# Will this change to a Trainium2 kernel pass its check?

The kernel runs 3 model parts in a row (switch, bloom560, glmedge) on the 8 cores of one Trainium2 chip. It is written with Tile and Bass and kept as a source tree under src/, which a build step joins into one file. The check builds it, runs it in the instruction-level simulator with the race detector on, and compares the outputs with a reference. The source before the change passes.

## The change

~~~diff
--- a/src/schedule.py
+++ b/src/schedule.py
@@ -70,10 +70,11 @@
     env.enter("sw.attn")
     t["v"] = env.sb("sw_v")
     v = sw_qkv.values(env, t)
-    sw_attend.attend(env, t, [lambda: (q(), v[0]()), lambda: (q_b(), v[1](), q_a()), v[2], busiest.by_core])
+    sw_attend.attend(env, t, [lambda: (q(), v[0]()), lambda: (q_b(), v[1]()), v[2], q_a])
     sw_attend.swap(env, t)
     env.enter("sw.proj")
     sw_inputs.share_b(env, t)
+    busiest.by_core()
     busiest.rounds()
     sw_project.add_own(env, t)
     keep_warm(env, 2, "low")
--- a/src/switch/plan.py
+++ b/src/switch/plan.py
@@ -9,7 +9,7 @@
     *(Slot(f"sw_ht{n}", (4, KD, 128), "sw.norm", "sw.attn") for n in range(2)),
     Slot("sw_raw_w", (KD, 192), "sw.norm", "sw.qkv", bufs=3),
     Slot("sw_ga", (KD,), "sw.norm", "sw.qkv"),
-    Slot("sw_wq", (KD, 128), "sw.norm", "sw.qkv"),
+    Slot("sw_wq", (KD, 128), "sw.norm", "sw.attn"),
     Slot("sw_wk", (KD, 128), "sw.norm", "sw.qkv"),
     Slot("sw_wv", (KD, 128), "sw.norm", "sw.attn"),
     Slot("sw_bias_a", (BIAS_A + 64,), "sw.norm", "sw.attn"),
--- a/src/switch/qkv.py
+++ b/src/switch/qkv.py
@@ -75,5 +75,5 @@
             accumulate(env, banks[j // 4][:, j % 4, :], ((t["ht"][j // 4][:, j % 4, k, :], t["wv"][:, k, :]) for k in range(KD)))
     def copy(n):
         evacuate(env, t["v"][:, 4 * n:4 * n + 4, :], banks[n][:], "act")
-    return [lambda: products(0, 1), lambda: (products(2, 3), copy(0), products(4)), lambda: (products(5, 6, 7), copy(1))]
+    return [lambda: products(0, 1), lambda: (products(2, 3), copy(0)), lambda: (products(4, 5, 6, 7), copy(1))]
 
~~~

## Review

The change moves q_a within sw.attn and busiest.by_core from sw.attn to sw.proj, lengthens the life of sw_wq and shifts one product in the values. What does src/schedule.py issue before, inside and after the attention phase, and what are q, q_a and q_b there?

~~~text
$ cat -n src/schedule.py | sed -n '1,80p'
1	from src.bloom import attend as bl_attend
2	from src.bloom import inputs as bl_inputs
3	from src.bloom import mlp as bl_mlp
4	from src.bloom import norm as bl_norm
5	from src.bloom import output as bl_output
6	from src.bloom import project as bl_project
7	from src.bloom import qkv as bl_qkv
8	from src.bloom.plan import BL_SLOTS
9	from src.common.env import Env
10	from src.common.linear import keep_warm, spread
11	from src.common.plan import COMMON_SLOTS, attention_slots
12	from src.common.vectors import LATE
13	from src.glm import down as gl_down
14	from src.glm import hidden as gl_hidden
15	from src.glm import inputs as gl_inputs
16	from src.glm import output as gl_output
17	from src.glm import prep as gl_prep
18	from src.glm.plan import GL_SLOTS
19	from src.switch import attend as sw_attend
20	from src.switch import combine as sw_combine
21	from src.switch import inputs as sw_inputs
22	from src.switch import project as sw_project
23	from src.switch import qkv as sw_qkv
24	from src.switch import route as sw_route
25	from src.switch.config import BIAS_A, BIAS_B
26	from src.switch.plan import SW_SLOTS
27	ORDER = ["sw.norm", "sw.qkv", "sw.attn", "sw.proj", "sw.combine", "bl.norm", "bl.qkv", "bl.attn", "bl.proj", "bl.hot",
28	         "bl.cold", "gl.hidden", "gl.down", "bl.last", "gl.out"]
29	def run(tc, ins, outs):
30	    slots = COMMON_SLOTS + SW_SLOTS + BL_SLOTS + GL_SLOTS + attention_slots("sw") + attention_slots("bl")
31	    env = Env(tc, ins, outs, slots, ORDER, sw_inputs.SW_LOADS + bl_inputs.BL_LOADS + gl_inputs.GL_LOADS)
32	    with tc.manual_schedule():
33	        switch(env)
34	        bloom(env)
35	        glm(env)
36	    env.close()
37	def switch(env):
38	    t, b = env.t, env.b
39	    env.enter("sw.norm")
40	    env.find_core()
41	    sw_inputs.load_gain(env, t)
42	    sw_attend.open_swap(env, t)
43	    env.consts.first()
44	    sw_inputs.load_tokens(env, t)
45	    sw_inputs.load_weights(env, t, "qk")
46	    sw_inputs.load_gates(env, t)
47	    sent = sw_qkv.norm(env, t)
48	    sw_inputs.load_weights(env, t, "v", sent)
49	    sw_inputs.load_tables(env, t, sent)
50	    sw_qkv.gained_weights(env, t, "qk", env.nc.vector)
51	    busiest = sw_route.Busiest(env, t)
52	    busiest.masks()
53	    t["gm"] = env.sb("sw_gm")
54	    spread(env, t["gm"], t["gm_row"], ("act", "act"))
55	    sw_inputs.load_own(env, t, sw_qkv.first_half(env, t))
56	    late = env.vec.load(LATE, "v_late_rows")
57	    env.w.open("start")
58	    env.consts.rest()
59	    sw_attend.prepare(env, t)
60	    sw_qkv.gained_weights(env, t, "v", env.nc.gpsimd)
61	    sw_inputs.spread_table(env.nc.gpsimd, t["bias_b"], BIAS_B)
62	    bl_inputs.clear_folded(env, b)
63	    bl_inputs.load_norm(env, b)
64	    env.enter("sw.qkv")
65	    q, q_b, q_a = sw_qkv.second_half(env, t, lambda: sw_inputs.spread_table(env.nc.vector, t["bias_a"], BIAS_A))
66	    bl_inputs.load_slope(env, b)
67	    env.w.small_loads()
68	    env.consts.orders()
69	    sw_inputs.share_wo(env, t)
70	    env.enter("sw.attn")
71	    t["v"] = env.sb("sw_v")
72	    v = sw_qkv.values(env, t)
73	    sw_attend.attend(env, t, [lambda: (q(), v[0]()), lambda: (q_b(), v[1](), q_a()), v[2], busiest.by_core])
74	    sw_attend.swap(env, t)
75	    env.enter("sw.proj")
76	    sw_inputs.share_b(env, t)
77	    busiest.rounds()
78	    sw_project.add_own(env, t)
79	    keep_warm(env, 2, "low")
80	    sw_route.load_most(env, t)
~~~

In the old code q_a ran in the second hook after v[1], and busiest.by_core in the fourth; now q_a is the fourth hook and by_core follows share_b. What do q, q_b, q_a and values in src/switch/qkv.py read and write?

~~~text
$ cat -n src/switch/qkv.py | sed -n '1,80p'
1	import concourse.bass as bass
2	from src.common.kinds import ALU, F32, P, bcast
3	from src.common.linear import accumulate, evacuate, keep_warm
4	from src.common.norms import inverse_root, sum_squares
5	from src.common.transpose import transpose_blocks
6	from src.switch.config import D, EPS, KD
7	def norm(env, t):
8	    nc, scales, scaled, flipped = env.nc, {}, {}, {}
9	    def squares(g):
10	        ss = scales[g] = env.sb("sw_ss")
11	        for i in (0, 1):
12	            sum_squares(env, ss[:, i:i + 1], t["x"][2 * g + i][:], env.sb("sw_sq")[:], on="act" if i else "dve")
13	    def scale(i):
14	        xs = scaled[i] = env.sb("sw_xs")
15	        nc.vector.tensor_scalar(out=xs[:], in0=t["x"][i][:], scalar1=scales[i // 2][:, i % 2:i % 2 + 1], scalar2=None, op0=ALU.mult)
16	    def flip(i):
17	        flipped[i] = transpose_blocks(env, "low" if i % 2 else "mid", scaled.pop(i), KD, step=KD)
18	    def copy(i):
19	        tiles = t["ht"][i // 2][:].rearrange("p (a two) k t -> p a two (k t)", two=2)
20	        return nc.vector.tensor_copy(out=tiles[:, i % 2, bass.ds(env.half, 1), :], in_=flipped.pop(i)[:].rearrange("p k t -> p (k t)").unsqueeze(1))
21	    def tile(i):
22	        return lambda rank: t["ht"][i // 2][:, i % 2 * 2 + rank % 2, :, :].rearrange("p k t -> p (k t)")
23	    keep_warm(env, 12, "half")
24	    squares(0)
25	    inverse_root(env, scales[0][:], scales[0][:], 1.0 / D, EPS)
26	    squares(1)
27	    scale(0), scale(1)
28	    flip(0), flip(1)
29	    inverse_root(env, scales[1][:], scales[1][:], 1.0 / D, EPS)
30	    copy(0), scale(2), copy(1)
31	    keep_warm(env, 2, "half")
32	    scale(3)
33	    flip(2), flip(3)
34	    copy(2)
35	    last = copy(3)
36	    t["swap"].run(*(t["swap"].to_peer(tile(i), tile(i), t["ht"][i // 2][:, :, :, :]) for i in range(4)))
37	    keep_warm(env, 6, "half")
38	    return last
39	def gained_weights(env, t, names, on):
40	    ga = bcast(t["g_a"][:], 64)
41	    for name in names:
42	        raw = t["raw_" + name]
43	        w = t["w" + name] = env.sb("sw_w" + name)
44	        on.tensor_tensor(out=w[:, :, 0:64], in0=raw[:, :, bass.ds(env.half * 64, 64)], in1=ga, op=ALU.mult)
45	        on.tensor_tensor(out=w[:, :, 64:128], in0=raw[:, :, 128:192], in1=ga, op=ALU.mult)
46	def backwards(ap):
47	    return ap.rearrange("p (n t) -> p n t", t=P)[:, :, ::-1]
48	def product(env, t, name, n, bank):
49	    return accumulate(env, bank.rearrange("p (i t) -> p i t", i=4), (
50	        (t["w" + name][:, k, :], t["ht"][n][:, :, k, :]) for k in range(KD)))[0]
51	def first_half(env, t):
52	    t["q_ps"], t["k_ps"] = env.ps("lows", [P, 1024], F32), [env.ps("half", [P, 512], F32) for _ in range(2)]
53	    first = product(env, t, "q", 0, t["q_ps"][:, 0:512])
54	    product(env, t, "k", 0, t["k_ps"][0][:])
55	    return first
56	def second_half(env, t, beside):
57	    t["k"] = [env.sb(f"sw_k{n}") for n in range(2)]
58	    tiles = t["q_ps"][:].rearrange("p (n t) -> p n t", t=P)
59	    def copy_q(n, on):
60	        evacuate(env, backwards(t["q"][n][0:64, :]), tiles[0:64, n * 4:n * 4 + 4], on, scale=0.125)
61	    def copy_b():
62	        evacuate(env, backwards(t["qb"][64:128, :]), tiles[64:128, bass.ds(env.half * 4, 4), :], "dve", scale=0.125)
63	    copy_q(0, "dve")
64	    beside()
65	    evacuate(env, t["k"][0][:], t["k_ps"][0][:], "act")
66	    product(env, t, "k", 1, t["k_ps"][1][:])
67	    evacuate(env, t["k"][1][:], t["k_ps"][1][:], "act")
68	    return lambda: product(env, t, "q", 1, t["q_ps"][:, 512:1024]), copy_b, lambda: copy_q(1, "act")
69	def values(env, t):
70	    banks = {}
71	    def products(*tiles):
72	        for j in tiles:
73	            if j % 4 == 0:
74	                banks[j // 4] = env.ps("mid", [P, 4, P], F32)
75	            accumulate(env, banks[j // 4][:, j % 4, :], ((t["ht"][j // 4][:, j % 4, k, :], t["wv"][:, k, :]) for k in range(KD)))
76	    def copy(n):
77	        evacuate(env, t["v"][:, 4 * n:4 * n + 4, :], banks[n][:], "act")
78	    return [lambda: products(0, 1), lambda: (products(2, 3), copy(0), products(4)), lambda: (products(5, 6, 7), copy(1))]
~~~

In src/switch/attend.py, which heads or halves of q does each step read?

~~~text
$ cat -n src/switch/attend.py | sed -n '1,80p'
1	import concourse.bass as bass
2	from src.common.attention import Group, Pipeline, Step, Unit
3	from src.common.exchange import RING, Link
4	from src.common.kinds import P
5	from src.common.linear import evacuate
6	def open_swap(env, t):
7	    t["mix_in"], t["ht"], t["wo"] = env.sb("sw_mix_in"), *([env.sb(f"sw_{name}{n}") for n in range(2)] for name in ("ht", "wo"))
8	    t["swap"] = Link(env, [t["mix_in"][:], *(tile[:, :, :, :] for tile in (*t["ht"], t["wo"][1]))], RING)
9	def prepare(env, t):
10	    t["mix_t"] = env.sb("sw_mix_t")
11	    t["q"], t["qb"] = [env.sb(f"sw_q{n}") for n in range(2)], env.sb("sw_qb")
12	    for n in range(2):
13	        env.nc.gpsimd.memset(t["q"][n][64:128, :], 0.0)
14	    env.nc.gpsimd.memset(t["qb"][0:64, :], 0.0)
15	    env.nc.gpsimd.memset(t["mix_t"][64:128, :, :], 0.0)
16	ORDER = [(0, i) for i in range(3)] + [(1, i) for i in range(4)] + [(0, i) for i in range(3, 8)]
17	def attend(env, t, extra):
18	    nc = env.nc
19	    mix_t = t["mix_t"]
20	    def flip(head, i):
21	        part, at = slice(head * 64, head * 64 + 64), 0 if i == 7 else i % 4
22	        def end(bank, mix, first, last):
23	            nc.tensor.matmul(bank[part, at, :], lhsT=mix[:, 0:64], rhs=env.consts.mirror[:], start=first, stop=last,
24	                             skip_group_check=True)
25	        return end
26	    def head_a(first, last, on):
27	        def end(bank):
28	            evacuate(env, mix_t[0:64, first:last + 1, :], bank[0:64, :, :], on)
29	        return end
30	    def head_b(bank):
31	        nc.vector.tensor_copy(out=mix_t[64:128, bass.ds(env.half * 4, 4), :], in_=bank[64:128, :, :])
32	        t["marks"] = [send(env, t, 1)]
33	    def unit(head, i):
34	        part, place = slice(head * 64, head * 64 + 64), slice(i % 4 * P, (i % 4 + 1) * P)
35	        q, bias, first = ((t["q"][i // 4], t["bias_a"], 896), (t["qb"], t["bias_b"], 384))[head]
36	        return Unit(q[:, place], lambda n, w: t["k"][n][:, 0:w], lambda j: t["v"][:, j, part],
37	                    bias[:, first - P * i:first - P * i + 1024], 1024, copy={6: "dve", 7: "apart"}.get(i, "turns"))
38	    groups = [Group({"A": (4, [head_a(0, 3, "act")]), "B": (4, [head_b])}), Group({"A": (3, [head_a(4, 6, "act")])}, "wide"),
39	              Group({"A": (1, [head_a(7, 7, "dve")])})]
40	    steps = [Step([unit(head, i)], flip(head, i), groups[(i >= 4) + (i == 7)], "AB"[head], "wide" if i == 7 else "low")
41	             for head, i in ORDER]
42	    Pipeline(env, "sw", steps).run(extra, 12, [
43	        ("values", 9), ("copy", 10, "dve"), ("invert", 10), ("scale", 9),
44	        ("flip", 11), ("copy", 11, "act"), ("finish", 7), ("invert", 11), ("copy", 11, "dve"), ("values", 10), ("scale", 10),
45	        ("end", 8), ("end", 9), ("values", 11), ("scale", 11), ("end", 10), ("finish", 10), ("end", 11), ("finish", 11)])
46	def send(env, t, head):
47	    part = slice(head * 64, head * 64 + 64)
48	    return t["swap"].broadcast(t["mix_in"][part, :, :], t["mix_t"][part, :, :], "rearrange", "R p S t -> S p R t")
49	def swap(env, t):
50	    for mark in (*t["marks"], send(env, t, 0)):
51	        mark()
52	    t["swap"].close()
~~~

The orders give steps 8 to 11 to head 0 with i from 4 to 7, reading q[1], which copy_q(1) writes in q_a; qb and v have their own hooks. The hook positions are to be found in the pipeline body of src/common/attention.py. Which banks do scores and values take there?

~~~text
$ cat -n src/common/attention.py | sed -n '1,80p'
1	from dataclasses import dataclass
2	from typing import Any, Callable
3	from src.common.kinds import ACT, ALU, BF16, F32, P, bcast
4	HEAD = 64
5	@dataclass
6	class Unit:
7	    q: Any
8	    k: Callable
9	    v: Callable
10	    bias: Any
11	    width: int
12	    place: int = 0
13	    copy: str = "turns"
14	class Group:
15	    def __init__(self, parts: dict, bank="low"):
16	        self.parts, self.bank, self.ps, self.count = parts, bank, None, dict.fromkeys(parts, 0)
17	class Step:
18	    def __init__(self, units, flip: Callable, group: Group, part="", bank="low"):
19	        self.units, self.flip, self.group, self.part, self.bank = units, flip, group, part, bank
20	        self.out = self.total = self.inv = None
21	class Pipeline:
22	    def __init__(self, env, layer, steps):
23	        self.env, self.nc, self.layer, self.steps = env, env.nc, layer, steps
24	        self.units = [(step, unit) for step in steps for unit in step.units]
25	        self.s_ps, self.p, self.t_ps, self.pt = {}, {}, {}, {}
26	    def sb(self, name):
27	        return self.env.sb(f"{self.layer}_at_{name}")
28	    def scores(self, i):
29	        if i == len(self.units):
30	            return
31	        unit = self.units[i][1]
32	        ps = self.s_ps[i] = self.env.ps("wide", [P, 1024], F32)
33	        if unit.width < 640 and i > len(self.units) // 2:
34	            self.nc.tensor.matmul(ps[:, 0:256], lhsT=self.env.consts.ident[:], rhs=self.env.consts.warm[:, 0:256],
35	                                  start=True, stop=True)
36	        for n in range(0, unit.width, 512):
37	            w = min(512, unit.width - n)
38	            mm = self.nc.tensor.matmul(ps[:, n:n + w], lhsT=unit.q, rhs=unit.k(n // 512, w), start=True, stop=True)
39	            if i == n == 0:
40	                self.env.w.open(f"{self.layer}.attn", mm)
41	    def softmax(self, i):
42	        step, unit = self.units[i]
43	        w, s, top = unit.width, self.sb("s"), self.sb("top")
44	        self.nc.vector.tensor_tensor_reduce(out=s[:, :w], in0=self.s_ps.pop(i)[:, :w], in1=unit.bias, scale=-1.0,
45	                                            scalar=3.0e38, op0=ALU.add, op1=ALU.min, accum_out=top[:])
46	        if step.total is None:
47	            step.total = self.sb("sum")
48	        p = self.p[i] = self.sb("p")
49	        self.nc.scalar.activation(out=p[:, :w], in_=s[:, :w], func=ACT.Exp, bias=top[:], scale=-1.0,
50	                                  accum_out=step.total[:, unit.place:unit.place + 1])
51	    def tiles(self, i):
52	        unit = self.units[i][1]
53	        tiles = unit.width // P
54	        return tiles, tiles if tiles < 4 or unit.copy == "dve" else (tiles + 1) // 2
55	    def flip(self, i):
56	        p, apart, (tiles, cut) = self.p.pop(i), self.units[i][1].copy == "apart", self.tiles(i)
57	        for on in ("act", "dve"):
58	            if on == "act" or apart:
59	                ps = self.env.ps("mid", [P, 8, P], BF16)
60	            self.t_ps[i, on] = ps
61	        for j in (*range(cut, tiles), *range(cut)) if apart else range(tiles):
62	            self.nc.tensor.transpose(self.t_ps[i, "dve" if j < cut else "act"][:, j, :], p[:, j * P:(j + 1) * P],
63	                                     self.env.consts.ident[:])
64	    def copy(self, i, on):
65	        (tiles, cut), ps = self.tiles(i), self.t_ps[i, on]
66	        if on == "dve":
67	            pt = self.pt[i, on] = self.sb("ptd" if cut <= 4 else "pt")
68	            self.nc.vector.tensor_copy(out=pt[:, :cut, :], in_=ps[:, :cut, :])
69	        elif cut < tiles:
70	            pt = self.pt[i, on] = self.sb("pta")
71	            self.nc.scalar.copy(out=pt[:, :tiles - cut, :], in_=ps[:, cut:tiles, :])
72	    def values(self, i):
73	        step, unit = self.units[i]
74	        if step.out is None:
75	            step.out = self.env.ps(step.bank, [P, len(step.units), HEAD], F32)
76	        tiles, cut = self.tiles(i)
77	        for j in range(tiles):
78	            pt = self.pt[i, "dve"][:, j, :] if j < cut else self.pt[i, "act"][:, j - cut, :]
79	            self.nc.tensor.matmul(step.out[:, unit.place, :], lhsT=pt, rhs=unit.v(j), start=j == 0, stop=j == tiles - 1)
80	    def last_of_step(self, i):
~~~

The schedule moved by_core from the fourth hook to after share_b. Where in src/ are by_core, its slot and the rounds defined and used?

~~~text
$ grep -rnE 'by_core|Busiest|rounds|share_b|share_wo|"lows"|"mid"' src
src/bloom/norm.py:33:    flipped = [turn_blocks(env, bank, xh[:, k:NEW], KQ // 2, KQ, env.consts.natural) for bank, k in (("mid", 0), ("low", KQ // 2))]
src/bloom/norm.py:44:    flipped = [transpose_blocks(env, bank, xh[:, half * 512:(half + 1) * 512], KD // 2) for half, bank in ((0, "mid"), (1, "low"))]
src/bloom/mlp.py:12:    bank = env.ps("low" if b["turn"] % 2 else "mid", [P, 2, HALF], F32)
src/bloom/project.py:14:    b["proj_ps"] = [env.ps(bank, [P, part.stop - part.start], F32) for bank, part in zip(("mid", "low", "mid"), PIECES)]
src/bloom/qkv.py:26:        self.vs = [env.ps("mid", [P, 4, P], F32) for _ in range(2)]
src/switch/experts.py:19:RING = ["mid", "low", "mid", "low"]
src/switch/experts.py:74:    banks = [env.ps(bank, [P, D // 2], F32) for bank in ("mid", "low")]
src/switch/inputs.py:47:def share_wo(env, t):
src/switch/inputs.py:51:def share_b(env, t):
src/switch/route.py:4:class Busiest:
src/switch/route.py:7:        for n in ("mask", "each", "most", "by_core", "rounds", "mown", "pos"):
src/switch/route.py:16:    def by_core(self):
src/switch/route.py:17:        nc, t, ps = self.nc, self.t, self.env.ps("mid", [P, 2, EXPERTS], F32)
src/switch/route.py:21:        nc.vector.tensor_copy(out=t["by_core"][:, 0:1], in_=t["most"][:, 0:1])
src/switch/route.py:23:    def rounds(self):
src/switch/route.py:24:        nc, t, row = self.nc, self.t, self.env.ps("mid", [P, P], F32)
src/switch/route.py:25:        nc.tensor.matmul(row[0:1, :], lhsT=t["by_core"][:, 0:1], rhs=self.env.consts.ident[:], start=True, stop=True)
src/switch/route.py:27:        nc.vector.tensor_copy(out=t["rounds"][0:1, :], in_=t["most"][0:1, 1:2])
src/switch/route.py:29:    t["most_here"] = env.nc.values_load(t["rounds"][0:1, 0:1], min_val=0, max_val=P)
src/switch/project.py:7:    t["proj_ps"] = [env.ps(bank, [P, THIRD], F32) for bank in ("mid", "low", "mid")]
src/switch/plan.py:36:    Slot("sw_by_core", (16,), "sw.norm", "sw.combine"),
src/switch/plan.py:40:    Slot("sw_rounds", (1,), "sw.norm", "sw.combine", "i32"),
src/switch/combine.py:15:def more_rounds(env, t):
src/switch/qkv.py:17:        flipped[i] = transpose_blocks(env, "low" if i % 2 else "mid", scaled.pop(i), KD, step=KD)
src/switch/qkv.py:52:    t["q_ps"], t["k_ps"] = env.ps("lows", [P, 1024], F32), [env.ps("half", [P, 512], F32) for _ in range(2)]
src/switch/qkv.py:74:                banks[j // 4] = env.ps("mid", [P, 4, P], F32)
src/schedule.py:51:    busiest = sw_route.Busiest(env, t)
src/schedule.py:69:    sw_inputs.share_wo(env, t)
src/schedule.py:73:    sw_attend.attend(env, t, [lambda: (q(), v[0]()), lambda: (q_b(), v[1](), q_a()), v[2], busiest.by_core])
src/schedule.py:76:    sw_inputs.share_b(env, t)
src/schedule.py:77:    busiest.rounds()
src/schedule.py:90:    sw_combine.more_rounds(env, t)
src/common/arena.py:7:BANKS = {"wide": (0, 2, 2), "half": (2, 1, 2), "mid": (4, 1, 2), "low": (6, 1, 2), "lows": (6, 2, 1)}
src/common/linear.py:7:def keep_warm(env, turns, bank="mid"):
src/common/linear.py:16:        ps = env.ps("low" if n % 2 else "mid", [P, width], F32)
src/common/attention.py:59:                ps = self.env.ps("mid", [P, 8, P], BF16)
src/glm/down.py:14:        ps = [env.ps(bank, [P, 4, OUT // 2], F32) for bank in ("mid", "low")]
src/glm/output.py:9:    ps, out = env.ps("mid" if h else "low", [P, OUT // 2], F32), env.sb(f"gl_sum{h}")
src/glm/hidden.py:8:    ps = {(name, n): env.ps("low" if n else "mid", [P, HALF], F32) for n in range(2) for name in ("gate", "up")}
src/glm/prep.py:8:    flipped = transpose_blocks(env, "low" if half else "mid", g["all"][:, half * 512:(half + 1) * 512], 4)
~~~

src/common/arena.py lays lows at banks 6 and 7, the same as low, and mid at 4 and 5; q_ps is in lows. Does the last part of the pipeline allocate low or read q[1] before the fourth hook?

~~~text
$ cat -n src/common/attention.py | sed -n '80,150p'
80	    def last_of_step(self, i):
81	        return 0 <= i < len(self.units) and self.units[i][0].units[-1] is self.units[i][1]
82	    def invert(self, i):
83	        if self.last_of_step(i):
84	            step, n = self.units[i][0], len(self.units[i][0].units)
85	            step.inv = self.sb("inv")
86	            self.nc.vector.reciprocal(out=step.inv[:, :n], in_=step.total[:, :n])
87	    def scale(self, i):
88	        if self.last_of_step(i):
89	            step, n = self.units[i][0], len(self.units[i][0].units)
90	            step.mix = self.sb("mix")
91	            self.nc.vector.tensor_tensor(out=step.mix[:, :n * HEAD].rearrange("p (n c) -> p n c", n=n), in0=step.out[:],
92	                                         in1=bcast(step.inv[:, :n], HEAD), op=ALU.mult)
93	    def end(self, i):
94	        if self.last_of_step(i):
95	            step, group, part = self.units[i][0], self.units[i][0].group, self.units[i][0].part
96	            if group.ps is None:
97	                group.ps = self.env.ps(group.bank, [P, max(n for n, _ in group.parts.values()), P], F32)
98	            group.count[part] += 1
99	            step.flip(group.ps, step.mix, group.count[part] == 1, group.count[part] == group.parts[part][0])
100	            return group.count[part] == group.parts[part][0]
101	    def finish(self, i):
102	        step = self.units[i][0]
103	        for copy in step.group.parts[step.part][1]:
104	            copy(step.group.ps)
105	    def run(self, extra, turns, tail):
106	        self.scores(0)
107	        for i in range(turns):
108	            self.scores(i + 1)
109	            self.softmax(i)
110	            self.invert(i - 2)
111	            if i >= 3:
112	                self.values(i - 3)
113	            if i >= 1:
114	                self.flip(i - 1)
115	            self.scale(i - 3)
116	            if i >= 1:
117	                self.copy(i - 1, "act")
118	            if i >= 2:
119	                self.copy(i - 2, "dve")
120	            if i < len(extra):
121	                extra[i]()
122	            if self.end(i - 4) and i + 1 < turns:
123	                self.finish(i - 4)
124	        for what, *args in tail:
125	            getattr(self, what)(*args)
~~~

by_core takes a mid bank and writes t["by_core"], and rounds reads it, as the grep listed. Which engines and other data does Busiest in src/switch/route.py touch?

~~~text
$ cat -n src/switch/route.py | sed -n '1,50p'
1	from src.common.kinds import ALU, AX, BF16, F32, P, bcast
2	from src.switch.config import EXPERTS, SLOTS, STACK
3	FAR = 4096.0
4	class Busiest:
5	    def __init__(self, env, t):
6	        self.env, self.nc, self.t = env, env.nc, t
7	        for n in ("mask", "each", "most", "by_core", "rounds", "mown", "pos"):
8	            t[n] = env.sb("sw_" + n)
9	    def masks(self):
10	        nc, t = self.nc, self.t
11	        nc.vector.tensor_scalar(out=t["mask"][:], in0=t["gates"][:], scalar1=0.0, scalar2=None, op0=ALU.not_equal)
12	        with nc.allow_low_precision("counts up to 8"):
13	            nc.vector.reduce_sum(out=t["each"][:], in_=t["mask"][:].rearrange("p n e -> p e n"), axis=AX.X)
14	        nc.vector.tensor_scalar(out=t["mown"][:], in0=t["gown"][:], scalar1=0.0, scalar2=None, op0=ALU.not_equal)
15	        nc.vector.tensor_scalar(out=t["pos"][:], in0=t["mown"][:], scalar1=-FAR, scalar2=FAR, op0=ALU.mult, op1=ALU.add)
16	    def by_core(self):
17	        nc, t, ps = self.nc, self.t, self.env.ps("mid", [P, 2, EXPERTS], F32)
18	        nc.tensor.matmul(ps[:, 0, :], lhsT=self.env.consts.block[:], rhs=t["each"][:], start=True, stop=True)
19	        nc.tensor.matmul(ps[:, 1, :], lhsT=self.env.consts.before[:], rhs=t["mown"][:], start=True, stop=True)
20	        nc.vector.reduce_max(out=t["most"][:, 0:1], in_=ps[:, 0, :], axis=AX.X)
21	        nc.vector.tensor_copy(out=t["by_core"][:, 0:1], in_=t["most"][:, 0:1])
22	        nc.vector.tensor_tensor(out=t["pos"][:], in0=t["pos"][:], in1=ps[:, 1, :], op=ALU.add)
23	    def rounds(self):
24	        nc, t, row = self.nc, self.t, self.env.ps("mid", [P, P], F32)
25	        nc.tensor.matmul(row[0:1, :], lhsT=t["by_core"][:, 0:1], rhs=self.env.consts.ident[:], start=True, stop=True)
26	        nc.vector.reduce_max(out=t["most"][0:1, 1:2], in_=row[0:1, :], axis=AX.X)
27	        nc.vector.tensor_copy(out=t["rounds"][0:1, :], in_=t["most"][0:1, 1:2])
28	def load_most(env, t):
29	    t["most_here"] = env.nc.values_load(t["rounds"][0:1, 0:1], min_val=0, max_val=P)
30	def pickers(env, t):
31	    nc = env.nc
32	    pick, gpick = t["pick"], t["gpick"]
33	    view = pick[:].rearrange("p (e s) -> p e s", e=EXPERTS)
34	    count = env.consts.count[:, 0:SLOTS].unsqueeze(1).broadcast_to([P, EXPERTS, SLOTS])
35	    nc.vector.tensor_tensor(out=view, in0=count, in1=bcast(t["pos"][:], SLOTS), op=ALU.is_equal)
36	    nc.vector.tensor_tensor(
37	        out=gpick[:].rearrange("p j (e c) -> p e j c", e=EXPERTS),
38	        in0=pick[:].rearrange("p (e j c) -> p e j c", e=EXPERTS, j=STACK),
39	        in1=t["gown"][:].unsqueeze(2).unsqueeze(3).broadcast_to([P, EXPERTS, STACK, SLOTS // STACK]), op=ALU.mult)
40	def turn_pickers(env, gpick, slot):
41	    turned = env.sb(slot)
42	    flipped = env.ps("low", [P, STACK, P], BF16)
43	    for j in range(STACK):
44	        env.nc.tensor.transpose(flipped[:, j, :], gpick[:, j, :], env.consts.ident[:])
45	    env.nc.vector.tensor_copy(out=turned[:], in_=flipped[:])
46	    return turned
47	def setup(env, t):
48	    for n in ("pick", "gpick"):
49	        t[n] = env.sb("sw_" + n)
50	    pickers(env, t)
~~~

accumulate, evacuate and keep_warm come from src/common/linear.py. On which engine do they run?

~~~text
$ cat -n src/common/linear.py | sed -n '1,60p'
1	from src.common.kinds import ACT, ALU, F32, P
2	def accumulate(env, out, pairs, start=True, stop=True):
3	    pairs = list(pairs)
4	    mms = [env.nc.tensor.matmul(out, lhsT=lhsT, rhs=rhs, start=start and i == 0, stop=stop and i == len(pairs) - 1)
5	           for i, (lhsT, rhs) in enumerate(pairs)]
6	    return mms[0], mms[-1]
7	def keep_warm(env, turns, bank="mid"):
8	    ps = env.ps(bank, [P, 512], F32)
9	    for _ in range(turns):
10	        last = env.nc.tensor.matmul(ps[:], lhsT=env.consts.ident[:], rhs=env.consts.warm[:], start=True, stop=True)
11	    return last
12	def pieces(env, widths, product, each):
13	    at = 0
14	    for n, width in enumerate(widths):
15	        part = slice(at, at + width)
16	        ps = env.ps("low" if n % 2 else "mid", [P, width], F32)
17	        product(ps, part)
18	        each(ps, part)
19	        at += width
20	def spread(env, out, row, engines):
21	    width = row.shape[-1] // len(engines)
22	    for n, on in enumerate(engines):
23	        part = slice(n * width, (n + 1) * width)
24	        ps = env.ps("low", [P, width], F32)
25	        accumulate(env, ps[:], [(env.consts.ones[0:1, :], row[:, part])])
26	        evacuate(env, out[:, part], ps[:], on)
27	def evacuate(env, out, in_, on, scale=None, bias=None):
28	    nc = env.nc
29	    if on == "act":
30	        if scale is None and bias is None:
31	            return nc.scalar.copy(out=out, in_=in_)
32	        if bias is None:
33	            return nc.scalar.mul(out=out, in_=in_, mul=scale)
34	        return nc.scalar.activation(out=out, in_=in_, func=ACT.Identity, bias=bias, scale=1.0 if scale is None else scale)
35	    if scale is None and bias is None:
36	        return nc.vector.tensor_copy(out=out, in_=in_)
37	    if bias is None:
38	        return nc.vector.tensor_scalar(out=out, in0=in_, scalar1=scale, scalar2=None, op0=ALU.mult)
39	    if scale is None:
40	        return nc.vector.tensor_scalar(out=out, in0=in_, scalar1=bias, scalar2=None, op0=ALU.add)
41	    return nc.vector.tensor_scalar(out=out, in0=in_, scalar1=scale, scalar2=bias, op0=ALU.mult, op1=ALU.add)
~~~

run places values(0) in turn 3 ahead of the fourth hook, and values opens a low bank on q_ps, still to be read by copy_q(1). Which docs lines state the reuse and release rules?

~~~text
$ grep -rnE 'offset=|overlap|releas|manual_schedule|deadlock|cycle of|last use|reused' docs
(library or docs, not printed)
~~~

Docs file trainium-docs/programming-models/02-tile.md, lines 48 to 50, covers overlapping tiles at hand-set offsets. What must be finished before the first write?

~~~text
$ cat -n docs/trainium-docs/programming-models/02-tile.md | sed -n '24,84p'
(library or docs, not printed)
~~~

How does the manual schedule order the instructions of each engine, in program order or otherwise?

~~~text
$ grep -rnE 'manual_schedule|program order' docs/trainium-docs/programming-models/02-tile.md
(library or docs, not printed)
~~~

02-tile.md says a first write waits for the last use of earlier written tiles on its bytes, and that manual engines keep the written order. What does its manual schedule section say of the written order?

~~~text
$ cat -n docs/trainium-docs/programming-models/02-tile.md | sed -n '180,215p'
(library or docs, not printed)
~~~

## Verdict

1. The change moves q_a from the second hook to the fourth, by_core behind share_b, and product 4 one hook later; sw_wq lives through sw.attn.
2. q_a is copy_q(1, "act") (src/switch/qkv.py lines 59-60, 68): the scalar engine reads q_ps, which is in lows. src/common/arena.py line 7 puts lows and low both at banks 6 and 7.
3. In run (src/common/attention.py lines 105-121) turn 3 issues values(0), flip(2), copy(2, "act"), then the fourth hook. values(0) opens step.out in low (line 75). Before, q_a was in turn 1, ahead of it.
4. Tile makes the first write of a tile wait for the last use of earlier tiles on its bytes, and run keeps every engine in written order (src/schedule.py line 32). The matmul of values(0) waits for copy_q(1); copy_q(1) stands behind copy(2, "act") (line 71); that copy needs the transposes of flip(2) (line 62), which stand behind values(0). This cycle likely fires.
5. The mid banks: banks[1] is now opened in turn 2, after copy(0); no cycle was found there, though it was not worked through fully. by_core still precedes rounds, its reader, on the vector and tensor engines.
6. The fit of sw_wq is open but light: the placement was not computed in full. q[1] is first read by scores(8), after turn 3.

Forecast: deadlock.

## The check

~~~text
tile_stack_switch_bloom560_glmedge.py: 43 modules, 1931 lines
E   concourse.bass_interp.DeadlockException: Deadlock detected!
E   Tile low_110_1313 (needed by I-1314, InstMatmult from src/common/attention.py:79) is waiting for a slot of tag 'low' of pool 'banks' (bufs=2); live tiles on the bytes of that tag's free slots: lows_53_787.
E   If tiles on the same bytes must be live at the same time, give one of them other bytes, for example with offset= or a larger ring window.
Core 0 deadlocked waiting for tile slot low_110_1313 (space=PSUM, bytes=262144, tag=Some("low_banks_98")) in I-1314
(cores stuck: [0]; every core's waits and its program are in check.log)
1 failed
~~~

## Finding the cause

The build stopped at attention.py line 79, values, with the live tile lows_53_787 on the bytes of low: the cycle named before. Does q_a in the third hook, ahead of values(0) in turn 3, cure it?

Tile's scheduler stops at the matmul of src/common/attention.py line 79, whose tile low_110_1313 finds lows_53_787 live on its bytes. lows is taken in src/switch/qkv.py line 52 (q_ps), and BANKS in src/common/arena.py puts it at banks 6 and 7 together with low. The last reader of q_ps is q_a, copy_q(1, "act"). The change made q_a the fourth hook, which run issues in turn 3 after values(0), flip(2) and copy(2, "act"). In written order values(0) waits on the tensor engine for copy_q(1); copy_q(1) stands on the scalar engine behind copy(2, "act"), which needs flip(2), which stands behind values(0). The hook list in src/schedule.py, line 73, set it off. In the third hook q_a is written in turn 2, before values(0) of turn 3; on the scalar engine it then stands ahead of copy(2, "act"), and it needs the product of the first hook.

~~~diff
--- a/src/schedule.py
+++ b/src/schedule.py
@@ -70,7 +70,7 @@
     env.enter("sw.attn")
     t["v"] = env.sb("sw_v")
     v = sw_qkv.values(env, t)
-    sw_attend.attend(env, t, [lambda: (q(), v[0]()), lambda: (q_b(), v[1]()), v[2], q_a])
+    sw_attend.attend(env, t, [lambda: (q(), v[0]()), lambda: (q_b(), v[1]()), lambda: (q_a(), v[2]())])
     sw_attend.swap(env, t)
     env.enter("sw.proj")
     sw_inputs.share_b(env, t)
~~~

The build likely finds an order and the check passes: q_ps has its last use in turn 2, before values(0) of turn 3 takes a low bank, and q[1] is written before scores(8). The later by_core and the products of the third hook likely bring no cycle.

~~~text
tile_stack_switch_bloom560_glmedge.py: 43 modules, 1931 lines
Relative error of output 0 in the simulator: 4.004e-03
Relative error of output 1 in the simulator: 6.717e-03
Relative error of output 2 in the simulator: 7.653e-03
1 passed
~~~

## Why

The build stopped in Tile's scheduler: the matmul of values in src/common/attention.py, line 79, waited for a low slot while q_ps, a lows tile, was live on the same banks, 6 and 7. The change had made q_a the fourth hook, and q_a is copy_q(1), the last reader of q_ps, on the scalar engine. In turn 3 it stood there behind copy(2, "act"), which reads the transposes of flip(2), and these follow values(0) on the tensor engine: a cycle. Moving q_a alone into the third hook, in turn 2, made the check pass with the rest of the change in place.

In these versions, q_a written in turn 1 or turn 2, before values(0) took a low bank, held; written after it in turn 3, it failed.

Read before the verdict: src/schedule.py:1-80, src/switch/qkv.py:1-80, src/switch/attend.py:1-80, src/common/attention.py:1-80, src/common/attention.py:80-150, src/switch/route.py:1-50, src/common/linear.py:1-60, docs/trainium-docs/programming-models/02-tile.md:24-84, docs/trainium-docs/programming-models/02-tile.md:180-215.
